# Will this change to a Trainium2 kernel pass its check?

The kernel runs 3 model parts in a row (pe, gru, lumina) on the 8 cores of one Trainium2 chip. It is written with Tile and Bass and kept as a source tree under src/, which a build step joins into one file. The check builds it, runs it in the instruction-level simulator with the race detector on, and compares the outputs with a reference. The source before the change passes.

## The change

~~~diff
--- a/src/pe/first.py
+++ b/src/pe/first.py
@@ -51,8 +51,9 @@
     def product(self, n, which, line=None):
         for part in project.product(self.k, self.p, n, which, line):
             part()
+    def turn_values(self, n, at, free):
+        project.turn_values(self.k, self.p, n, at, free)
     def values(self, n, line):
-        project.turn_values(self.k, self.p, n, (self.k.act, self.tables[2]))
         project.values(self.k, self.p, n, line)
     def spread(self, *which):
         sb, c = self.k.sb, CHUNKS[LOCAL]
@@ -87,10 +88,10 @@
         k.pool.chain(k.nc.gpsimd.memset(k.sb.pe_xo[rows, 1], 0.0))
     f.sums(0, 0, 1)
     f.root(0)
+    f.sums(1, 0)
+    f.scale(0)
     warm(k, project.BANK_SPARE, 3)
     f.early()
-    f.sums(1, 0)
-    f.scale(0)
     f.turn(0)
     f.sums(1, 1)
     f.root(1)
@@ -123,40 +124,49 @@
     f.summed(0, K, k.act)
     f.summed(0, Q, k.dve)
     f.table(1)
+    warm(k, project.BANK_SPARE, 8)
     f.ready(1)
     f.product(1, K)
     f.product(1, Q)
     f.angled(1, K)
     f.summed(1, K, k.act)
+    f.ready(2)
+    f.product(2, K)
     f.angled(1, Q)
-    f.product(1, V, k.dve)
-    f.summed(1, Q, k.dve)
+    f.summed(1, Q, k.act)
+    f.angled(2, K)
     f.blank(8, 9)
     consts.load_minus(k, loads.minus)
     vectors.load_late(k, loads.late)
-    f.ready(2)
-    f.product(2, K)
     p = f.p
+    part = project.product(k, p, 1, V, k.dve, 4)
+    part[0]()
+    part[1]()
+    f.summed(2, K, k.act)
+    s = attention.begin(k, p, f.n)
+    for i in (2, 3):
+        s.early(k, 1)
+        part[i]()
     calls = lambda which, bank, free: project.product(k, p, 2, which, None, 4, bank, free)
     part = calls(Q, project.BANKS_PRODUCT[V], lambda: p.raw[1, V])
-    s = attention.begin(k, p, f.n)
+    f.turn_values(0, 0, (k.act, f.tables[2]))
     for i in range(2):
         s.early(k, 1)
         part[i]()
-    f.angled(2, K)
-    part[2]()
-    part[3]()
-    f.summed(2, K, k.act)
-    loads.minus.done(k.pe)
-    s.early(k, 2)
+    f.turn_values(1, 256, (k.act, f.tables[2]))
     f.values(0, k.act)
     f.values(1, k.act)
-    f.angled(2, Q)
+    loads.minus.done(k.pe)
     def queries():
         k.pe.after(*p.values[2])
         f.summed(2, Q, k.act, project.BANK_SPARE)
-    p.beside = (*calls(V, project.BANK_SPARE, lambda: p.values[1]), lambda: None)
-    p.late = (lambda: f.values(2, k.act), lambda: None, queries)
+    def last_values():
+        f.angled(2, Q)
+        f.turn_values(2, 0, p.values[1])
+        f.values(2, k.act)
+    part = (*part[2:], *calls(V, project.BANK_SPARE, lambda: p.values[1]))
+    p.beside = (part[0], lambda: [part[1](), part[2]()], part[3], part[4], part[5])
+    p.late = (lambda: None, last_values, lambda: None, queries)
     p.vectors = f.vectors
     return p, s
 
--- a/src/pe/project.py
+++ b/src/pe/project.py
@@ -74,21 +74,20 @@
     outs = [(slice(64 * h, 64 * h + 64), dst[0:64, h, t0 : t0 + cols], line) for h in range(2)]
     bank = BANKS_TURN[which] if bank is None else bank
     s.turns[n, which] = rope.add(k, s.read[n, which][1], bank, cols, sb.pe_t1[:, which, 0:cols], sb.pe_t2[:, which, 0:cols], outs)
-def turn_values(k, s, n, free):
-    _, _, _, cols, _, _ = CHUNKS[ORDER[n]]
-    ps = k.sb.bank_bf(BANK_SPARE)[:, 0:cols]
+def turn_values(k, s, n, at, free):
+    cols = CHUNKS[ORDER[n]][3]
+    ps = k.sb.bank_bf(BANK_SPARE)[:, at : at + cols]
     k.pe.after(*free)
     k.pe.after(*s.raw[n, V])
-    k.pe.after(*s.values.get(n - 1, (k.act, 0)))
-    for at in range(0, cols, P):
-        inst = k.nc.tensor.transpose(ps[:, at : at + P], raw(k, n, V)[:, at : at + P], k.sb.k_ident[:, :])
-    s.turned[n] = k.pe.mark(inst)
-    s.read[n, V] = k.pe, s.turned[n]
+    for t in range(0, cols, P):
+        inst = k.nc.tensor.transpose(ps[:, t : t + P], raw(k, n, V)[:, t : t + P], k.sb.k_ident[:, :])
+    s.turned[n] = ps, k.pe.mark(inst)
+    s.read[n, V] = k.pe, k.pe.n
 def values(k, s, n, line):
     _, _, t0, cols, _, _ = CHUNKS[ORDER[n]]
-    tiles = slice(t0 // P, (t0 + cols) // P)
-    src = k.sb.bank_bf(BANK_SPARE)[:, 0:cols].rearrange("p (t h e) -> p t h e", h=2, e=64)
+    tiles, (ps, mark) = slice(t0 // P, (t0 + cols) // P), s.turned[n]
+    src = ps.rearrange("p (t h e) -> p t h e", h=2, e=64)
     dst = k.sb.pe_va[:, tiles].rearrange("p t (q e) -> p t q e", e=64)[:, :, 0:4:3]
-    line.after(k.pe, s.turned[n])
+    line.after(k.pe, mark)
     s.values[n] = line, line.mark((k.nc.scalar.copy if line is k.act else k.nc.vector.tensor_copy)(dst, src))
 
~~~

## Review

The diff moves transposes of the V projection into offsets of one spare PSUM bank and reorders products. What do the lines of src/pe/first.py set as order around the bank uses before the change?

~~~text
$ cat -n src/pe/first.py | sed -n '1,80p'
1	from src.common import banks, consts, rope, tables, vectors
2	from src.common.warm import warm
3	from src.lumina import mod
4	from src.pe import attention, norm, project
5	from src.pe.config import CHUNKS, GATHERED, LOCAL, ORDER, by_block
6	from src.pe.project import K, Q, V
7	IDLE = (4, 2, 1)
8	BANKS_TILE = banks.of("tile")[:2], banks.of("tile")[2:3], banks.of("tile")[3:]
9	def blank(k, i):
10	    sb, j, h = k.sb, i // 2 % 2, i % 2
11	    cols = slice(640 * j, 640 * j + 640)
12	    part, value = ((sb.pe_qa[64:128, h, cols], 0.0), (sb.pe_ka[64:128, h, cols], 1.0), (sb.pe_va[:, 5 * h : 5 * h + 5, 64:192], 1.0))[i // 4]
13	    k.pool.after(k.pool, k.pool.n)
14	    return k.pool.chain(k.nc.gpsimd.memset(part, value))
15	def gathered(table, cols):
16	    src, out = cols.rearrange("p (t i c h) -> p i c h t", t=8, i=8, c=8), []
17	    for i in GATHERED:
18	        first, blocks, at, n, _, _ = CHUNKS[i]
19	        dst = table[:, at : at + n].rearrange("p (c i h t) -> p i c h t", c=8, i=blocks, t=8)
20	        out.append((dst, src[:, first : first + blocks]))
21	    return out
22	class First:
23	    def __init__(self, k, loads):
24	        self.k, self.loads, self.n, self.p = k, loads, norm.Norm(), project.Chunks()
25	        self.angles, self.fold, self.make, self.tables = rope.Tables(k.sb.pe_angx, project.BANK_SPARE), project.Fold(), {}, {}
26	    def sums(self, t, *halves):
27	        norm.sums(self.k, self.n, t, self.loads.x[t], halves)
28	    def root(self, t):
29	        norm.root(self.k, self.n, t)
30	    def blank(self, *parts):
31	        for i in parts:
32	            self.p.blank = blank(self.k, i)
33	    def scale(self, t):
34	        norm.scale(self.k, self.n, t)
35	    def turn(self, t):
36	        norm.turn(self.k, self.n, t, BANKS_TILE[t], project.BANK_SPARE, IDLE[t])
37	    def send(self):
38	        norm.send(self.k, self.n, BANKS_TILE[norm.OWN])
39	    def keep(self, t):
40	        norm.keep(self.k, self.n, t, BANKS_TILE[t])
41	    def early(self):
42	        self.vector = vectors.turn_early(self.k, self.loads.early, project.BANKS_PRODUCT[V])
43	    def bias(self):
44	        project.fold_bias(self.k, self.fold, self.loads.qkv, self.vector)
45	    def gain(self):
46	        project.fold_gain(self.k, self.fold, self.vector)
47	    def ready(self, n):
48	        for pair in self.fold.scaled:
49	            self.k.pe.after(*pair)
50	        norm.ready(self.k, self.n, self.k.pe, ORDER[n])
51	    def product(self, n, which, line=None):
52	        for part in project.product(self.k, self.p, n, which, line):
53	            part()
54	    def values(self, n, line):
55	        project.turn_values(self.k, self.p, n, (self.k.act, self.tables[2]))
56	        project.values(self.k, self.p, n, line)
57	    def spread(self, *which):
58	        sb, c = self.k.sb, CHUNKS[LOCAL]
59	        tables = (sb.pe_cosT, sb.pe_sinT)
60	        self.loads.angles.done(self.k.pool)
61	        if which:
62	            jobs = [(sb.pe_angn[:, a], lambda cols, a=a: gathered(tables[a], cols)) for a in which]
63	        else:
64	            jobs = [(sb.pe_angn2[:, a], lambda cols, a=a: [(by_block(tables[a], c), cols.rearrange("p (i c b) -> p i c b", c=8, b=16))]) for a in range(2)]
65	        self.make[which] = self.angles.spread(self.k, jobs)
66	    def table(self, *which):
67	        mark = self.make[which]()
68	        for n in (1, 2) if which else (0,):
69	            self.tables[n] = mark
70	    def angled(self, n, which):
71	        project.angled(self.k, self.p, n, self.tables[n], which)
72	    def summed(self, n, which, line, bank=None):
73	        project.summed(self.k, self.p, n, which, line, bank)
74	    def vectors(self):
75	        k = self.k
76	        self.p.turns[2, Q].hold(k.pe)
77	        k.cols = vectors.turn(k, self.loads.late, project.BANK_SPARE)
78	    def condition(self):
79	        k = self.k
80	        k.pe.after(k.dve, self.vector)
~~~

The lines set that values() called turn_values with a wait on tables[2] and then copied, with the free wait on (act, tables[2]). What order does the rest of the file give for the calls of product, angled, summed and values?

~~~text
$ cat -n src/pe/first.py | sed -n '78,157p'
78	    def condition(self):
79	        k = self.k
80	        k.pe.after(k.dve, self.vector)
81	        k.silu = mod.condition(k, self.loads.cond, project.BANKS_PRODUCT[V])
82	        tables.use(k, tables.ATTENTION)
83	def run(k, loads):
84	    f = First(k, loads)
85	    loads.consts.done(k.pe)
86	    for rows in (slice(32, 64), slice(64, 128)):
87	        k.pool.chain(k.nc.gpsimd.memset(k.sb.pe_xo[rows, 1], 0.0))
88	    f.sums(0, 0, 1)
89	    f.root(0)
90	    warm(k, project.BANK_SPARE, 3)
91	    f.early()
92	    f.sums(1, 0)
93	    f.scale(0)
94	    f.turn(0)
95	    f.sums(1, 1)
96	    f.root(1)
97	    f.send()
98	    f.sums(2, 0, 1)
99	    f.root(2)
100	    f.condition()
101	    f.scale(1)
102	    f.turn(1)
103	    f.keep(1)
104	    f.scale(2)
105	    f.turn(2)
106	    f.keep(2)
107	    f.bias()
108	    f.gain()
109	    f.blank(0, 1)
110	    f.spread()
111	    warm(k, project.BANK_SPARE, 3)
112	    f.table()
113	    f.spread(0)
114	    f.ready(0)
115	    f.product(0, K)
116	    f.product(0, Q)
117	    f.angled(0, K)
118	    f.table(0)
119	    f.product(0, V, k.dve)
120	    f.angled(0, Q)
121	    f.spread(1)
122	    f.blank(2, 3, 4, 5, 6, 7)
123	    f.summed(0, K, k.act)
124	    f.summed(0, Q, k.dve)
125	    f.table(1)
126	    f.ready(1)
127	    f.product(1, K)
128	    f.product(1, Q)
129	    f.angled(1, K)
130	    f.summed(1, K, k.act)
131	    f.angled(1, Q)
132	    f.product(1, V, k.dve)
133	    f.summed(1, Q, k.dve)
134	    f.blank(8, 9)
135	    consts.load_minus(k, loads.minus)
136	    vectors.load_late(k, loads.late)
137	    f.ready(2)
138	    f.product(2, K)
139	    p = f.p
140	    calls = lambda which, bank, free: project.product(k, p, 2, which, None, 4, bank, free)
141	    part = calls(Q, project.BANKS_PRODUCT[V], lambda: p.raw[1, V])
142	    s = attention.begin(k, p, f.n)
143	    for i in range(2):
144	        s.early(k, 1)
145	        part[i]()
146	    f.angled(2, K)
147	    part[2]()
148	    part[3]()
149	    f.summed(2, K, k.act)
150	    loads.minus.done(k.pe)
151	    s.early(k, 2)
152	    f.values(0, k.act)
153	    f.values(1, k.act)
154	    f.angled(2, Q)
155	    def queries():
156	        k.pe.after(*p.values[2])
157	        f.summed(2, Q, k.act, project.BANK_SPARE)
~~~

Which banks, waits and marks does src/pe/project.py use in product, angled, summed and the first lines of turn_values before the change?

~~~text
$ cat -n src/pe/project.py | sed -n '1,80p'
1	from src.common import banks, rope
2	from src.common.names import ACT, P
3	from src.pe import norm
4	from src.pe.config import CHUNKS, KC, ORDER
5	Q, K, V = range(3)
6	BANKS_PRODUCT, BANKS_TURN, BANK_SPARE = [banks.of(n) for n in ("q", "k", "v")], banks.of("pair"), banks.of("spare")
7	BY_ACT = (0, 1)
8	class Fold:
9	    scaled, columns = (), 0
10	def fold_bias(k, f, weights, early):
11	    nc, sb = k.nc, k.sb
12	    weights.done(k.pe)
13	    k.pe.after(k.dve, early)
14	    ps = sb.bank(BANKS_PRODUCT[Q])
15	    for i in range(3):
16	        for c in range(KC):
17	            nc.tensor.matmul(ps[:, i : i + 1], lhsT=sb.w_qkv[:, i, c], rhs=sb.v_ba[:, c : c + 1], start=(c == 0), stop=False)
18	        inst = nc.tensor.matmul(ps[:, i : i + 1], lhsT=sb.v_bqkv[:, i], rhs=sb.k_ones[0:1, 0:1], start=False, stop=True)
19	    f.columns = k.pe.mark(inst)
20	def fold_gain(k, f, early):
21	    nc, sb = k.nc, k.sb
22	    for line in (k.act, k.dve):
23	        line.after(k.pe, f.columns)
24	        line.after(k.dve, early)
25	    nc.vector.tensor_copy(sb.v_cqk[:, :], sb.bank(BANKS_PRODUCT[Q])[:, 0:3])
26	    for c in range(KC):
27	        w, gain = sb.w_qkv[:, :, c], sb.v_gaf[:, c : c + 1]
28	        if c in BY_ACT:
29	            by_act = nc.scalar.activation(out=w, in_=w, func=ACT.Copy, scale=gain)
30	        else:
31	            by_dve = nc.vector.tensor_scalar_mul(w, w, gain)
32	    f.scaled = (k.act, k.act.mark(by_act)), (k.dve, k.dve.mark(by_dve))
33	class Chunks:
34	    def __init__(self):
35	        self.raw, self.read, self.turns, self.turned, self.values = {}, {}, {}, {}, {}
36	def raw(k, n, which):
37	    cols = CHUNKS[ORDER[n]][3]
38	    return (k.sb.pe_vb[:, n % 2] if which == V else k.sb.pe_qb[:, n % 2, which])[:, 0:cols]
39	def product(k, s, n, which, line=None, parts=1, bank=None, free=None):
40	    nc, sb, i, each = k.nc, k.sb, ORDER[n], KC // parts
41	    ps = sb.bank(BANKS_PRODUCT[which] if bank is None else bank)[:, 0 : CHUNKS[i][3]]
42	    def part(first):
43	        if n and not first:
44	            k.pe.after(*(free() if free else s.raw[n - 1, which]))
45	        for c in range(first, first + each):
46	            inst = nc.tensor.matmul(ps, lhsT=sb.w_qkv[:, which, c], rhs=norm.columns(k, i, c), start=(c == 0), stop=(c == KC - 1))
47	        if first + each == KC:
48	            out(inst)
49	    def out(inst):
50	        copier, dst, bias = line or k.act, raw(k, n, which), sb.v_cqk[:, which : which + 1]
51	        copier.after(k.pe, k.pe.mark(inst))
52	        copier.after(*s.read.get((n - 2, which), (k.act, 0)))
53	        if copier is k.act:
54	            inst = nc.scalar.activation(out=dst, in_=ps, func=ACT.Identity, bias=bias, scale=1.0)
55	        else:
56	            inst = nc.vector.tensor_scalar_add(dst, ps, bias)
57	        s.raw[n, which] = copier, copier.mark(inst)
58	    return [lambda at=at: part(at) for at in range(0, KC, each)]
59	def angled(k, s, n, tables, which):
60	    sb = k.sb
61	    _, _, t0, cols, _, _ = CHUNKS[ORDER[n]]
62	    before = s.turns.get((n - 1, which))
63	    k.dve.after(k.act, tables)
64	    s.read[n, which] = k.dve, rope.products(
65	        k, raw(k, n, which), s.raw[n, which], sb.pe_cosT[:, t0 : t0 + cols], sb.pe_sinT[:, t0 : t0 + cols],
66	        sb.pe_t1[:, which, 0:cols], sb.pe_t2[:, which, 0:cols], before.turned if before else None,
67	    )
68	def summed(k, s, n, which, line, bank=None):
69	    sb = k.sb
70	    _, _, t0, cols, _, _ = CHUNKS[ORDER[n]]
71	    dst, before = (sb.pe_qa, sb.pe_ka)[which], s.turns.get((n - 1, which))
72	    if before:
73	        before.hold(k.pe)
74	    outs = [(slice(64 * h, 64 * h + 64), dst[0:64, h, t0 : t0 + cols], line) for h in range(2)]
75	    bank = BANKS_TURN[which] if bank is None else bank
76	    s.turns[n, which] = rope.add(k, s.read[n, which][1], bank, cols, sb.pe_t1[:, which, 0:cols], sb.pe_t2[:, which, 0:cols], outs)
77	def turn_values(k, s, n, free):
78	    _, _, _, cols, _, _ = CHUNKS[ORDER[n]]
79	    ps = k.sb.bank_bf(BANK_SPARE)[:, 0:cols]
80	    k.pe.after(*free)
~~~

src/pe/project.py lines 33-80 showed raw with two slots by n % 2, and product waiting on free or raw[n-1]. First hazards: warm writes the spare bank while rope.Tables may still be read there; values 0 and 1 share that bank. src/pe/first.py line 25 names rope.Tables with BANK_SPARE, and the change adds a warm of 8 right after f.table(1). Which engine writes and reads the bank in src/common/rope.py, and what wait is given when the table mark is taken?

~~~text
$ cat -n src/common/rope.py | sed -n '1,80p'
1	from src.common.names import P
2	class Tables:
3	    def __init__(self, wide, bank):
4	        self.wide, self.bank, self.turned, self.copied = wide, bank, 0, 0
5	    def spread(self, k, jobs):
6	        nc, at = k.nc, 0
7	        k.pool.after(k.pe, self.turned)
8	        for angles, _ in jobs:
9	            n = angles.shape[1]
10	            src = angles.unsqueeze(3).broadcast_to([P, n, 32, 2])
11	            for half in range(2):
12	                spread = k.pool.mark(nc.gpsimd.tensor_copy(self.wide[:, at : at + n, half], src))
13	            at += n
14	        return lambda: self.turn(k, jobs, spread)
15	    def turn(self, k, jobs, spread):
16	        nc, sb, at = k.nc, k.sb, 0
17	        k.pe.after(k.pool, spread)
18	        k.pe.after(k.act, self.copied)
19	        ps, todo = sb.bank_bf(self.bank), []
20	        for angles, copies in jobs:
21	            n = angles.shape[1]
22	            for t in range(at, at + n):
23	                src = self.wide[:, t].rearrange("p h i two -> p (h i two)")
24	                inst = nc.tensor.transpose(ps[:, t * P : (t + 1) * P], src, sb.k_ident[:, :])
25	            todo += copies(ps[:, at * P : (at + n) * P])
26	            at += n
27	        self.turned = k.pe.mark(inst)
28	        k.act.after(k.pe, self.turned)
29	        for dst, src in todo:
30	            self.copied = k.act.mark(nc.scalar.copy(dst, src))
31	        return self.copied
32	class Turn:
33	    def __init__(self, raw, turned, read):
34	        self.raw, self.turned, self.read = raw, turned, read
35	    def hold(self, line):
36	        for pair in self.read:
37	            line.after(*pair)
38	def products(k, raw, raw_mark, cos, sin, t1, t2, free):
39	    k.dve.after(*raw_mark)
40	    k.dve.after(k.pe, free)
41	    k.nc.vector.tensor_mul(t1, raw, cos)
42	    return k.dve.mark(k.nc.vector.tensor_mul(t2, raw, sin))
43	def add(k, mark, bank, n, t1, t2, outs):
44	    nc, sb = k.nc, k.sb
45	    ps = sb.bank(bank)[:, 0:n]
46	    k.pe.after(k.dve, mark)
47	    nc.tensor.matmul(ps, lhsT=sb.k_ident[:, :], rhs=t1, start=True, stop=False)
48	    turned = k.pe.mark(nc.tensor.matmul(ps, lhsT=sb.k_turn[:, :], rhs=t2, start=False, stop=True))
49	    read = []
50	    for rows, dst, line in outs:
51	        line.after(k.pe, turned)
52	        read.append((line, line.mark((nc.scalar.copy if line is k.act else nc.vector.tensor_copy)(dst, ps[rows]))))
53	    return Turn(mark, turned, read)
~~~

The change puts f.sums(1, 0) and f.scale(0) before the first warm of run and adds another warm with count 8 on BANK_SPARE. Does src/common/warm.py wait on anything before it writes the bank, and does it mark what it wrote?

~~~text
$ cat -n src/common/warm.py | sed -n '1,40p'
1	def warm(k, bank, count):
2	    rhs = k.sb.k_mats[:, :, :].rearrange("p a b -> p (a b)")
3	    for _ in range(count):
4	        k.nc.tensor.matmul(k.sb.bank(bank), lhsT=k.sb.k_ident[:, :], rhs=rhs, start=True, stop=True)
~~~

src/common/warm.py lines 1-4 showed no wait, and src/common/rope.py lines 27-30 have act copying out of the bank after table(1). Hazard one is act reading the spare bank against warm writing. Where are bank, bank_bf, after, mark, chain and BANK_SPARE defined?

~~~text
$ grep -rnE 'def (bank|bank_bf|after|mark|chain|done|of|wait)\b|^class |BANK_SPARE|"spare"' src
src/main.py:11:class Kern:
src/pe/first.py:22:class First:
src/pe/first.py:25:        self.angles, self.fold, self.make, self.tables = rope.Tables(k.sb.pe_angx, project.BANK_SPARE), project.Fold(), {}, {}
src/pe/first.py:36:        norm.turn(self.k, self.n, t, BANKS_TILE[t], project.BANK_SPARE, IDLE[t])
src/pe/first.py:77:        k.cols = vectors.turn(k, self.loads.late, project.BANK_SPARE)
src/pe/first.py:90:    warm(k, project.BANK_SPARE, 3)
src/pe/first.py:111:    warm(k, project.BANK_SPARE, 3)
src/pe/first.py:157:        f.summed(2, Q, k.act, project.BANK_SPARE)
src/pe/first.py:158:    p.beside = (*calls(V, project.BANK_SPARE, lambda: p.values[1]), lambda: None)
src/pe/norm.py:6:class Norm:
src/pe/output.py:6:class Own:
src/pe/layer.py:9:class Loads:
src/pe/mlp.py:59:class RowsOf:
src/pe/project.py:6:BANKS_PRODUCT, BANKS_TURN, BANK_SPARE = [banks.of(n) for n in ("q", "k", "v")], banks.of("pair"), banks.of("spare")
src/pe/project.py:8:class Fold:
src/pe/project.py:33:class Chunks:
src/pe/project.py:79:    ps = k.sb.bank_bf(BANK_SPARE)[:, 0:cols]
src/pe/project.py:90:    src = k.sb.bank_bf(BANK_SPARE)[:, 0:cols].rearrange("p (t h e) -> p t h e", h=2, e=64)
src/pe/attention.py:11:class State:
src/gru/output.py:4:class Output:
src/gru/layer.py:16:class Entry:
src/gru/layer.py:35:class Early:
src/gru/steps.py:8:class Steps:
src/common/arena.py:16:class Arena:
src/common/arena.py:31:    def bank(self, first, count=1):
src/common/arena.py:33:    def bank_bf(self, first, count=1):
src/common/banks.py:8:    ("spare", (7,), "start", "qkv", ()),
src/common/banks.py:65:def of(name):
src/common/lines.py:2:class Line:
src/common/lines.py:8:    def mark(self, inst):
src/common/lines.py:12:    def chain(self, inst):
src/common/lines.py:16:    def after(self, line, value):
src/common/lines.py:20:class Batch:
src/common/lines.py:27:    def done(self, line):
src/common/stream.py:2:class Stream:
src/common/stream.py:25:    def wait(self, line, key):
src/common/results.py:3:class Rows:
src/common/rope.py:2:class Tables:
src/common/rope.py:32:class Turn:
src/common/exchange.py:5:class Exchange:
(46 lines in all)
~~~

The grep pointed to src/common/arena.py lines 31-33, src/common/banks.py lines 8 and 65 and src/common/lines.py lines 2-27. Does arena.py give raw banks without automatic ordering, or tiles that the library tracks?

~~~text
$ cat -n src/common/arena.py | sed -n '1,60p'
1	from src.common.names import BF, F32, P
2	from src.common.stages import STAGES
3	FIRST, END = 16512, 229344
4	BANK = 512
5	WIDTH = {BF: 2, F32: 4}
6	def row_bytes(shape, dtype):
7	    n = WIDTH[dtype]
8	    for d in shape[1:]:
9	        n *= d
10	    return n
11	def clash(a, b):
12	    (_, at_a, shape_a, type_a, from_a, to_a), (_, at_b, shape_b, type_b, from_b, to_b) = a, b
13	    bytes_meet = at_a < at_b + row_bytes(shape_b, type_b) and at_b < at_a + row_bytes(shape_a, type_a)
14	    stage = STAGES.index
15	    return bytes_meet and stage(from_a) <= stage(to_b) and stage(from_b) <= stage(to_a)
16	class Arena:
17	    def __init__(self, nc, rows):
18	        self.rows = list(rows)
19	        for i, a in enumerate(self.rows):
20	            assert a[1] % 32 == 0 and FIRST + a[1] + row_bytes(a[2], a[3]) <= END, a
21	            for b in self.rows[:i]:
22	                assert not clash(a, b), (a, b)
23	        self._whole = {}
24	        for name, at, shape, dtype, _, _ in self.rows:
25	            self._whole[name] = nc.alloc_sbuf_tensor_at(name, list(shape), dtype, offset=FIRST + at)
26	            setattr(self, name, self._whole[name])
27	        self._psum = nc.alloc_psum_tensor("psum_banks", [P, 8 * BANK], F32)
28	    def whole(self, names):
29	        shapes = {name: shape for name, _, shape, _, _, _ in self.rows}
30	        return [*(self._whole[n][tuple(slice(None) for _ in shapes[n])] for n in names), self._psum[:, :]]
31	    def bank(self, first, count=1):
32	        return self._psum[:, first * BANK : (first + count) * BANK]
33	    def bank_bf(self, first, count=1):
34	        return self.bank(first, count).bitcast(BF)
~~~

The earlier grep named src/common/lines.py with mark, chain and after. Does after skip waits that an earlier wait of the same line already covers, and how does mark count?

~~~text
$ cat -n src/common/lines.py | sed -n '1,45p'
1	from src.common.cores import arms
2	class Line:
3	    def __init__(self, tc, engine, name):
4	        self.e, self.name = engine, name
5	        self.sem = tc.alloc_semaphore(f"line_{name}")
6	        self.n = 0
7	        self.seen = {}
8	    def mark(self, inst):
9	        inst.then_inc(self.sem, 1)
10	        self.n += 1
11	        return self.n
12	    def chain(self, inst):
13	        value = self.mark(inst)
14	        self.after(self, value)
15	        return value
16	    def after(self, line, value):
17	        if value and self.seen.get(line.name, 0) < value:
18	            self.e.wait_ge(line.sem, value)
19	            self.seen[line.name] = value
20	class Batch:
21	    def __init__(self, tc, name):
22	        self.name, self.sem, self.n = name, tc.alloc_semaphore(f"batch_{name}"), 0
23	    def load(self, engine, out, in_):
24	        engine.dma_start(out=out, in_=in_).then_inc(self.sem, 16)
25	        self.n += 16
26	        return self
27	    def done(self, line):
28	        if line.seen.get(self.name, 0) < self.n:
29	            line.e.wait_ge(self.sem, self.n)
30	            line.seen[self.name] = self.n
31	def load_own(engine, loads):
32	    for _, rank in arms(engine):
33	        for batch, out, by_rank in loads:
34	            engine.dma_start(out=out, in_=by_rank[rank]).then_inc(batch.sem, 16)
35	    for batch, _, _ in loads:
36	        batch.n += 16
~~~

src/common/arena.py lines 27-32 allocate one PSUM tensor through nc and slice it by bank, and src/common/lines.py lines 16-19 emit a wait_ge only where the line has not yet waited for that value; Batch.done has a wait of its own. src/pe/project.py line 4 imports CHUNKS and ORDER from src/pe/config.py. Which sizes do ORDER, CHUNKS, LOCAL and GATHERED have, so that offsets 0 and 256 and the order of jobs can be worked out?

~~~text
$ grep -rnE . src/pe/config.py
1:from src.common.names import CORES, P
2:TOKENS, WIDTH, HIDDEN = 1280, 1024, 4096
3:KC = WIDTH // P
4:TILES = TOKENS // P
5:OWN = TOKENS // CORES
6:EPS = 1e-5
7:SCALE = 0.125
8:CHUNKS = ((0, 4, 0, 512, 64, 0), (4, 4, 512, 512, 64, 64), (8, 2, 1024, 256, 32, 128))
9:GATHERED, LOCAL = (0, 1), 2
10:ORDER = (LOCAL, *GATHERED)
11:def by_block(ap, chunk):
12:    _, blocks, at, n, _, _ = chunk
13:    return ap[:, at : at + n].rearrange("p (c i b) -> p i c b", c=CORES, i=blocks)
~~~

The lines of src/common/warm.py use k_mats, k_ident and the whole bank. How wide are k_mats, pe_angn, pe_angx, pe_cosT, pe_vb and the related rows, so that the columns that warm overwrites can be compared with the columns that act reads?

~~~text
$ grep -rnE '"(k_mats|k_ident|pe_angn|pe_angn2|pe_angx|pe_cosT|pe_sinT|pe_vb|pe_qb|pe_t1|pe_t2|pe_va)"|k_mats|k_ident =|k_turn =' src
src/pe/plan.py:15:    ("pe_t2", DN_HEAD_AT + 10240, (P, 2, 512), BF, "start", "qkv"),
src/pe/plan.py:16:    ("pe_angx", DN_HEAD_AT + 12288, (P, 8, 2, 32, 2), BF, "start", "qkv"),
src/pe/plan.py:17:    ("pe_vb", DN_HEAD_AT + 14336, (P, 2, 512), BF, "start", "qkv"),
src/pe/plan.py:21:    ("pe_qb", A0 + 20736, (P, 2, 2, 512), BF, "start", "qkv"),
src/pe/plan.py:22:    ("pe_t1", A0 + 27136, (P, 2, 512), BF, "start", "qkv"),
src/pe/plan.py:25:    ("pe_va", A0 + 39424, (P, 10, 256), BF, "start", "att"),
src/pe/plan.py:27:    ("pe_cosT", A0 + 44544, (P, 1280), BF, "qkv", "qkv"),
src/pe/plan.py:28:    ("pe_sinT", A0 + 47104, (P, 1280), BF, "qkv", "qkv"),
src/pe/plan.py:32:    ("pe_angn", A0 + 52224, (P, 2, 8, 32), BF, "start", "qkv"),
src/pe/plan.py:33:    ("pe_angn2", A0 + 53248, (P, 2, 2, 32), BF, "start", "qkv"),
src/common/warm.py:2:    rhs = k.sb.k_mats[:, :, :].rearrange("p a b -> p (a b)")
src/common/consts.py:5:    ("k_mats", 0, (P, 4, P), BF, "start", "end"),
src/common/consts.py:21:    sb.k_ident, sb.k_turn, sb.k_head, sb.k_ones = (sb.k_mats[:, i] for i in range(4))
src/common/consts.py:25:    batch.load(nc.scalar, sb.k_mats[:, :, :].rearrange("p a b -> p (a b)"), packed[:, :])
src/lumina/plan.py:71:HEADS_USE = ("k_mats", "k_minus", "pe_y0", "g_hT", "g_w_o", "g_b_o", "g_yT", "l_qa", "l_ka", "l_va", "l_m2", "l_PT", "l_lnr", "l_rl", "l_mix", "l_w_o", "l_send", "l_recv")
src/lumina/plan.py:72:MIDDLE_USE = ("k_mats", "k_eps", "pe_y0n", "g_yT", "g_y1", "l_mod", "l_g2", "l_recv", "l_x2", "l_xT", "l_x2b", "l_c", "l_sq2", "l_rstd", "l_h2", "l_h2all")
src/lumina/plan.py:74:    "k_mats", "l_mod", "l_recv", "l_x2", "l_h2all", "l_w_gate", "l_w_up", "l_w_down", "l_sg", "l_hid", "l_send", "l_c2", "l_y", "l_yn",
~~~

src/common/consts.py lines 5, 21 and 25 showed k_mats as 4 by 128 columns, so warm fills 512 float columns, the whole bank. src/common/rope.py line 18 lets pe wait for the earlier copies before the table transposes, while warm.py line 4 lacks such a wait. Does docs say how PSUM accesses that differ only in columns or in a shared bank are judged by the detector?

~~~text
$ grep -rnE 'PSUM.*(race|conflict|same bank)|bank conflict|PsumBankConflict|(race|races).*PSUM' docs
(library or docs, not printed)
~~~

In docs/trainium-docs/memories/02-psum.md, lines 11, 189 and 206 speak of two engines on one bank and quadrant, lines 189 and 206 whatever bytes they touch; line 206 also speaks of Tile serialising. Does the rule of line 206 speak of a tensor that is laid out by hand?

~~~text
$ cat -n docs/trainium-docs/memories/02-psum.md | sed -n '185,215p'
(library or docs, not printed)
~~~

docs 02-psum.md line 206 says that Tile itself puts the accesses to a bank in order, and leaves it to the writer of a raw bacc kernel to place the semaphores; PSUM here is one tensor sliced by hand, and hand waits are likely the sole order. Does the check report an unordered access on bank 7?

## Verdict

1. The change adds warm(BANK_SPARE, 8) directly after f.table(1), and splits turn_values from values, with chunk 0 at column 0 and chunk 1 at column 256 of bank 7.
2. Before: rope.py line 18 made PE wait for the earlier table copies, and turn_values waited for tables[2] and values[n-1] (project.py lines 80-82).
3. Now, warm: rope.py lines 24-30 have PE transpose 8 tiles of 128 columns (plan.py line 32), so 1024 BF columns fill bank 7, and ACT copy them out. warm.py lines 2-4 write 4 x 128 = 512 F32 columns, the same bytes, without a wait. PE takes no ACT wait between the two, so ACT's reads and PE's writes are unordered. This likely fires.
4. Now, values: values(0) waits for turned[0] alone, while turn_values(1) lost its wait for values[0]. Columns 0:256 and 256:768 are disjoint, but 02-psum.md line 206 judges by bank and quadrant; this likely fires too.
5. Closed: pe_vb slot 0 is rewritten after read[0,V] (project.py line 52). Bank 7 passes from product(2,V) to turn_values(2) through raw[2,V], then to queries through values[2].
6. A data race weighs most.

Forecast: data race.

## The check

~~~text
tile_stack_pe_gru_lumina.py: 48 modules, 2316 lines
E   concourse.bass_interp.WorkerRaceCondition: Worker process crashed during simulation: 1 (exit code 1), 2 (exit code 1), 3 (exit code 1), 4 (exit code 1), 5 (exit code 1), 6 (exit code 1), 7 (exit code 1), 8 (exit code 1)
E   Worker 1 raised bass_rust.PsumBankConflict: PSUM bank conflict (core 0): Activation READ(psum_banks) and the earlier PE WRITE(psum_banks) both use PSUM bank 7, partitions 0-31, and nothing orders them: the earlier instruction is PE instruction #131 and engine Activation is only synchronized with PE instructions through #129. Two engines may not access one 2048-byte PSUM bank within the same 32-partition quadrant at the same time, reads included and whether or not their bytes overlap (here partitions 0-127 on PE and 0-127 on Activation): the bank is one single-ported RAM per partition and the hardware does not arbitrate. On trn2 the NEFF runs to completion and NRT reports TRAINIUM_NC_ERROR_TYPE_PSUM_COLLISION (NRT_EXEC_COMPLETED_WITH_ERR, code 1004), a colliding read can return corrupted data and a colliding Activation or DVE write is mostly dropped; measured for every pairing of a PE write, an Activation read or write and a DVE read or write in one block, clean across quadrants and across banks. Order the two with a semaphore wait, or put them on different banks. (neuron-cc's sch
E   Prior Instruction I-934 :  PE Matmult out=[dt.float32@psum_banks_set+3584:[[4096, 128], [1, 512]]] in=[dt.bfloat16@timed_kernel/k_mats_94_set:[[512, 128], [1, 512]], dt.bfloat16@timed_kernel/k_mats_94_set:[[512, 128], [1, 128]]] start_tensor_calc=True stop_tensor_calc=True tile_size=(128, 128) tile_position=(0, 0)  layer=timed_kernel
E   Current Instruction I-931 : ACT TensorCopy wait:S[line_pe]>=15 out=[dt.bfloat16@timed_kernel/pe_sinT_133_set:[[1280, 128], [16, 4], [64, 8], [1, 16]]] in=[dt.bfloat16@psum_banks_set+7168:[[8192, 128], [1, 64], [128, 8]]]  update:S[line_act]++1 layer=timed_kernel
E   Prior WRITE AP: PhysicalAccessPattern(ap=[[4096, 128], [1, 512]], offset=3584, dtype=dt.float32, dynamic_ap_info=None, memref='psum_banks', memsetref='psum_banks_set', shape_register=None, bass_ap=None)
E   Current READ AP: PhysicalAccessPattern(ap=[[8192, 128], [1, 64], [128, 8]], offset=7168, dtype=dt.bfloat16, dynamic_ap_info=None, memref='psum_banks', memsetref='psum_banks_set', shape_register=None, bass_ap=None)
E   Prior Instruction Traceback:
E     File "test_sim_stack_pe_gru_lumina.py", line 1161, in test_tile_stack_pe_gru_lumina
E       _rtest()
E     File "test_sim_stack_pe_gru_lumina.py", line 867, in test_tile_stack_pe_gru_lumina
E       _ret = tile_stack_pe_gru_lumina_kernel(tc, ins, outs)
E     File "src/main.py:35, in tile_stack_pe_gru_lumina_kernel
E       schedule__run(k)
E     File "src/schedule.py:15, in schedule__run
E       schedule__stages(k)
E     File "src/schedule.py:21, in schedule__stages
E       y, last_product, entry, angles = pe_layer__run(k)
E     File "src/pe/layer.py:27, in pe_layer__run
E       projected, s = pe_first__run(k, loads)
E     File "src/pe/first.py:127, in pe_first__run
E       common_warm__warm(k, pe_project__BANK_SPARE, 8)
E     File "src/common/warm.py:4, in common_warm__warm
E       k.nc.tensor.matmul(k.sb.bank(bank), lhsT=k.sb.k_ident[:, :], rhs=rhs, start=True, stop=True)
E   Current Instruction Traceback:
E     File "test_sim_stack_pe_gru_lumina.py", line 1161, in test_tile_stack_pe_gru_lumina
E       _rtest()
E     File "test_sim_stack_pe_gru_lumina.py", line 867, in test_tile_stack_pe_gru_lumina
E       _ret = tile_stack_pe_gru_lumina_kernel(tc, ins, outs)
E     File "src/main.py:35, in tile_stack_pe_gru_lumina_kernel
E       schedule__run(k)
E     File "src/schedule.py:15, in schedule__run
E       schedule__stages(k)
E     File "src/schedule.py:21, in schedule__stages
E       y, last_product, entry, angles = pe_layer__run(k)
E     File "src/pe/layer.py:27, in pe_layer__run
E       projected, s = pe_first__run(k, loads)
E     File "src/pe/first.py:126, in pe_first__run
E       f.table(1)
E     File "src/pe/first.py:68, in table
E       mark = self.make[which]()
...
E       return lambda: self.turn(k, jobs, spread)
E     File "src/common/rope.py:30, in turn
E       self.copied = k.act.mark(nc.scalar.copy(dst, src))
E   (The other workers' errors are in this exception's `raised`, and on stderr.)
1 failed
~~~

## Finding the cause

The check reported it: ACT's table copy reads bank 7 unordered with PE's warm of src/pe/first.py line 127. Which places in src read or write the tile banks, so that bank 0 can take this warm, and where does line.after use the turned mark?

~~~text
$ grep -rnE 'BANKS_TILE|BANKS_EARLY|of\("tile"\)|line\.after\(k\.pe, mark\)|turned\[n\]|\.turned\b|BANK_SPARE, 8' src
src/pe/first.py:8:BANKS_TILE = banks.of("tile")[:2], banks.of("tile")[2:3], banks.of("tile")[3:]
src/pe/first.py:36:        norm.turn(self.k, self.n, t, BANKS_TILE[t], project.BANK_SPARE, IDLE[t])
src/pe/first.py:38:        norm.send(self.k, self.n, BANKS_TILE[norm.OWN])
src/pe/first.py:40:        norm.keep(self.k, self.n, t, BANKS_TILE[t])
src/pe/first.py:127:    warm(k, project.BANK_SPARE, 8)
src/pe/norm.py:8:        self.sums, self.stats, self.roots, self.rows, self.turned, self.copied = {}, {}, {}, {}, {}, {}
src/pe/norm.py:36:        s.turned[t, i] = k.pe.mark(inst)
src/pe/norm.py:43:        line.after(k.pe, s.turned[OWN, i])
src/pe/norm.py:51:    k.act.after(k.pe, s.turned[t, 0])
src/pe/layer.py:36:        marks = [*projected.read.values(), *((k.pe, turn.turned) for turn in projected.turns.values())]
src/pe/mlp.py:69:        self.turned = k.pe.mark(inst)
src/pe/mlp.py:72:        k.act.after(k.pe, self.turned)
src/pe/project.py:35:        self.raw, self.read, self.turns, self.turned, self.values = {}, {}, {}, {}, {}
src/pe/project.py:66:        sb.pe_t1[:, which, 0:cols], sb.pe_t2[:, which, 0:cols], before.turned if before else None,
src/pe/project.py:84:    s.turned[n] = ps, k.pe.mark(inst)
src/pe/project.py:88:    tiles, (ps, mark) = slice(t0 // P, (t0 + cols) // P), s.turned[n]
src/pe/project.py:91:    line.after(k.pe, mark)
src/pe/attention.py:6:BANKS_SCORE, BANKS_OUT, BANKS_EARLY = banks.of("score"), banks.of("out"), banks.of("tile")[:2]
src/pe/attention.py:15:        self.score_ring, self.early_ring = softmax.Pass(BANKS_SCORE), softmax.Pass(BANKS_EARLY)
src/common/rope.py:4:        self.wide, self.bank, self.turned, self.copied = wide, bank, 0, 0
src/common/rope.py:7:        k.pool.after(k.pe, self.turned)
src/common/rope.py:27:        self.turned = k.pe.mark(inst)
src/common/rope.py:28:        k.act.after(k.pe, self.turned)
src/common/rope.py:34:        self.raw, self.turned, self.read = raw, turned, read
src/lumina/reduce.py:9:    line.after(k.pe, mark)
~~~

The grep showed the tile banks used through first.py lines 36-40 and attention.py line 6, and the turned mark awaited at project.py line 91. Does the kernel pass with this warm on bank 0, and with each copy of values also waiting for the latest transpose into bank 7?

PsumBankConflict on bank 7: ACT's TensorCopy into pe_sinT (rope.py line 30, from f.table(1), first.py line 126) waits for PE count 15, and PE matmul #131 from the added warm at first.py line 127 follows without any ACT wait, since warm.py has none. Bank 0 is free there: norm.send's ACT copy from it precedes norm.keep's ACT copies, for which f.ready(0) made PE wait, and the next user is the early ring on PE. The same rule is broken by the change in turn_values(1): it dropped the wait for values[0], so PE writes columns 256:768 of bank 7 while values(0), which waits for turned[0] alone, may read columns 0:256. Waiting for the latest turned mark orders that pair.

~~~diff
--- a/src/pe/first.py
+++ b/src/pe/first.py
@@ -124,7 +124,7 @@
     f.summed(0, K, k.act)
     f.summed(0, Q, k.dve)
     f.table(1)
-    warm(k, project.BANK_SPARE, 8)
+    warm(k, BANKS_TILE[norm.OWN][0], 8)
     f.ready(1)
     f.product(1, K)
     f.product(1, Q)
--- a/src/pe/project.py
+++ b/src/pe/project.py
@@ -88,6 +88,6 @@
     tiles, (ps, mark) = slice(t0 // P, (t0 + cols) // P), s.turned[n]
     src = ps.rearrange("p (t h e) -> p t h e", h=2, e=64)
     dst = k.sb.pe_va[:, tiles].rearrange("p t (q e) -> p t q e", e=64)[:, :, 0:4:3]
-    line.after(k.pe, mark)
+    line.after(k.pe, max(mark for _, mark in s.turned.values()))
     s.values[n] = line, line.mark((k.nc.scalar.copy if line is k.act else k.nc.vector.tensor_copy)(dst, src))
 
~~~

The check will likely pass: the warm writes bank 0, whose ACT reader PE already awaited, and ACT copies the values of chunks 0 and 1 after both transposes have ended. The remaining risk is another bank order that the changed sequence of the second chunk opened.

~~~text
tile_stack_pe_gru_lumina.py: 48 modules, 2316 lines
Relative error of output 0 in the simulator: 2.944e-03
Relative error of output 1 in the simulator: 4.073e-03
Relative error of output 2 in the simulator: 4.555e-03
1 passed
~~~

The fix was run again with one part left out at a time (lines of the changed kernel):
- src/pe/first.py:127: needed; without it: E   concourse.bass_interp.WorkerRaceCondition: Worker process crashed during simulation: 1 (exit code 1), 2 (exit code 1), 3 (exit code 1), 4 (exit code 1), 5 (exit code 1), 6 (exit code 1), 7 (exit c
- src/pe/project.py:91: needed; without it: E   concourse.bass_interp.WorkerRaceCondition: Worker process crashed during simulation: 1 (exit code 1), 2 (exit code 1), 3 (exit code 1), 4 (exit code 1), 5 (exit code 1), 6 (exit code 1), 7 (exit c

## Why

The warm added at src/pe/first.py line 127 makes PE write bank 7 right after f.table(1), whose ACT copies read that bank. warm.py has no wait, so nothing orders them; the check raised PsumBankConflict for the copy into pe_sinT and PE instruction #131. The change also took from turn_values(1) its wait for values[0], so its transposes could meet ACT's copy of chunk 0 in other columns of bank 7. With the warm on bank 0 and values waiting for the latest turned mark, the check passed; leaving out either edit gave a WorkerRaceCondition. For the second edit the shortened output names no pair, so that mechanism rests on the source. In these runs a PE warm unordered with ACT's reads of bank 7 failed; what passed put the warm on bank 0.

Read before the verdict: src/pe/first.py:1-80, src/pe/first.py:78-157, src/pe/project.py:1-80, src/common/rope.py:1-80, src/common/warm.py:1-40, src/common/arena.py:1-60, src/common/lines.py:1-45, docs/trainium-docs/memories/02-psum.md:185-215.
